# Will this change to a Trainium2 kernel pass its check?

The kernel runs 3 model parts in a row (eva02, sana, gemma270) on the 8 cores of one Trainium2 chip. It is written with Tile and Bass and kept as a source tree under src/, which a build step joins into one file. The check builds it, runs it in the instruction-level simulator with the race detector on, and compares the outputs with a reference. The source before the change passes.

## The change

~~~diff
--- a/src/common/consts.py
+++ b/src/common/consts.py
@@ -29,9 +29,8 @@
         s.dve.wait(s.dve, n)
         for p in (0, 64):
             s.dve.sig(nc.vector.memset(self.first[p:p + 1, :], 1.0))
-        s.uses(self.first)
     def cast(self, s, i):
         s.dve.wait_dma(self.landed[i], 16)
-        s.uses(self.full, self.half, self.small)
+        s.uses(self.full, self.half)
         return s.dve.sig(self.nc.vector.tensor_copy(self.half[:, i], self.full[:, i]))
 
--- a/src/eva02/attention.py
+++ b/src/eva02/attention.py
@@ -17,38 +17,36 @@
     pr.read[6], pr.read[7] = b[0:1], b[1:2]
     pr.scale((K, 0), a)
     pr.scale((Q, 0))
-    pr.part((V, 0), (0, 1), eight)
+    pr.part((K, 1), every, (0, 1, 2, 3, 4))
     pr.turn((K, 0))
     pr.turn((Q, 0))
-    pr.part((V, 0), (2, 3), (0, 1, 2))
+    pr.part((K, 1), every, (5, 6, 7))
     mx.pairs.read = {2: a, 0: pr.read[0] + pr.read[1]}
     for u in ((K, 0), (Q, 0)):
         s.pe.wait(*pr.turned[u])
     mx.unit(0, 0, 2)
-    pr.part((V, 0), (2, 3), (3, 4, 5, 6, 7))
+    pr.scale((K, 1), b)
+    pr.part((Q, 1), every, (0, 1, 2))
     mx.unit(1, 0, 0)
-    pr.part((K, 1), every, (0, 1, 2))
+    pr.part((Q, 1), every, (3, 4))
+    pr.turn((K, 1))
     mx.unit(2, 0, 2)
-    pr.part((K, 1), every, (3, 4, 5))
+    pr.part((Q, 1), every, (5, 6, 7))
+    env.stream.lift("start", s, s.pe, pr.last)
     mx.unit(3, 0, 0)
-    pr.part((K, 1), every, (6, 7))
-    pr.scale((K, 1), b)
-    pr.part((Q, 1), every, (0, 1, 2, 3))
-    pr.turn((K, 1))
-    pr.part((Q, 1), every, (4, 5))
+    pr.part((V, 0), (0, 1), eight)
     s.pe.wait(*pr.turned[K, 1])
     mx.unit(0, 1, 2)
-    pr.part((Q, 1), every, (6, 7))
-    env.stream.lift("start", s, s.pe, pr.last)
+    pr.scale((Q, 1))
+    pr.part((V, 0), (2, 3), eight)
     mx.unit(1, 1, 0)
-    pr.scale((Q, 1))
-    pr.part((V, 1), every, (0, 1, 2))
+    pr.part((V, 1), every, (0, 1))
+    pr.turn((Q, 1))
+    mx.unit(2, 1, 2)
+    pr.part((V, 1), every, (2, 3))
     pr.values(0, 6)
-    mx.unit(2, 1, 2)
-    pr.turn((Q, 1))
-    pr.part((V, 1), every, (3, 4))
     mx.unit(3, 1, 0)
-    pr.part((V, 1), every, (5, 6, 7))
+    pr.part((V, 1), every, (4, 5, 6, 7))
     mx.pairs.read[1] = pr.read[2]
     mx.pairs.read[3] = pr.read[6] + pr.read[7]
 def run(env, s, t):
--- a/src/eva02/layer.py
+++ b/src/eva02/layer.py
@@ -1,4 +1,7 @@
 from src.eva02 import attention, gate, hidden, mlp_in, own_norm
+def load(env, t):
+    with env.lanes.section("e_load") as s:
+        own_norm.load(env, s, t, lambda n: env.ins["eva02_" + n])
 def run(env, t, ex):
     section, g = env.lanes.section, lambda n: env.ins["eva02_" + n]
     with section("e_norm") as s:
--- a/src/eva02/own_norm.py
+++ b/src/eva02/own_norm.py
@@ -5,7 +5,18 @@
 from src.common.warm import spin
 from src.eva02.config import EPS, half
 from src.eva02.tables import expand
-def loads(env, s, t, g):
+def load(env, s, t, g):
+    nc, c = env.nc, env.consts
+    zero = s.pool.sig(nc.gpsimd.memset(t["m_row"][:], 0.0))
+    queues(env, s, t, g)
+    c.start(s)
+    s.pe.wait(s.dve, s.dve.n)
+    spin(nc, s, env.arena, 3, c.ones, t["m_row"][:, 0:512], 1, [(s.pool, zero)])
+    s.pool.wait_dma(env.sem("x3"), 16)
+    s.hold(s.pool, s.pool.sig(nc.gpsimd.memset(t["parts"][:], 0.0)), t["parts"])
+    s.hold(s.pool, zero, t["m_row"])
+    s.reads(t["x4"], t["vrow"], t["angles"], t["x_own"], env.rows.tile, c.full, c.half, c.small, c.first)
+def queues(env, s, t, g):
     nc, c = env.nc, env.consts
     x = lambda i: nc.sync.dma_start(out=t["x4"][:, i], in_=g("x")[i * 128:i * 128 + 128, :]).then_inc(env.sem(f"x{i}"), 16)
     def row(at, n, name):
@@ -54,13 +65,8 @@
         return s.dve, s.dve.sig(self.nc.vector.tensor_scalar(out=out, in0=src, scalar1=m["mv"][:, 1:2], scalar2=m["rs"][:, 0:1], op0=ADD, op1=MULT))
 def run(env, s, t, g):
     nc, ar, c, x = env.nc, env.arena, env.consts, t["x4"]
-    loads(env, s, t, g)
-    c.start(s)
-    zero = s.pool.sig(nc.gpsimd.memset(t["m_row"][:], 0.0))
-    s.hold(s.pool, s.pool.sig(nc.gpsimd.memset(t["parts"][:], 0.0)), t["parts"])
     expand(env, s, t)
-    s.pe.wait(s.dve, s.dve.n)
-    warm = lambda n: spin(nc, s, ar, 3, c.ones, t["m_row"][:, 0:512], n, [(s.pool, zero)])
+    warm = lambda n: spin(nc, s, ar, 3, c.ones, t["m_row"][:, 0:512], n, [])
     norms = {i: RowNorm(env, s, f"e_a{i}", EPS) for i in (0, 2, 3)}
     norms[1] = ActNorm(env, s, "e_a1", EPS, x[:, 1], t["junk"][:])
     pe_read, act_read = {}, {}
@@ -94,14 +100,15 @@
     norms[1].finish()
     s.pe.wait(s.dve, c.cast(s, 0))
     chunk(2, 0)
+    columns(env, s, t)
     turn(0)
+    warm(2)
     chunk(2, 1)
     norms[2].finish()
     evacuate(0)
-    columns(env, s, t)
     gains(env, s, t, range(0, 4))
     turn(1)
-    warm(2)
+    warm(1)
     chunk(3, 0, 1)
     evacuate(1)
     norms[3].finish()
@@ -119,7 +126,7 @@
     added()
     c.cast(s, 1)
     nc.scalar.preload_act_table_set("natural_log_exp_and_others")
-    s.uses(t["m_row"], x, t["xh"], t["junk"], t["x_own"], env.rows.tile, t["angles"], t["vrow"])
+    s.uses(t["m_row"], x, t["xh"], t["junk"], t["angles"], t["vrow"])
 def columns(env, s, t):
     nc, ps = env.nc, env.arena.bank(6)[:, 0:16]
     s.pe.wait_dma(env.sem("vrow"), 32)
--- a/src/eva02/project.py
+++ b/src/eva02/project.py
@@ -1,7 +1,7 @@
 from src.common.ops import FN, MULT
 from src.eva02.config import half
 Q, K, V = 0, 1, 2
-BANK = {(K, 0): 0, (Q, 0): 1, (V, 0): 2, (K, 1): 3, (Q, 1): 2, (V, 1): 3}
+BANK = {(K, 0): 0, (Q, 0): 1, (K, 1): 2, (Q, 1): 3, (V, 0): 2, (V, 1): 3}
 TURN = {(K, 0): 6, (Q, 0): 7, (K, 1): 6, (Q, 1): 7}
 class Projections:
     def __init__(self, env, s, t, gained):
--- a/src/schedule.py
+++ b/src/schedule.py
@@ -42,6 +42,7 @@
     env.stream.then("h_mlp", lambda s: cache.load_values(env, s, t, 0))
     env.stream.then("stats", lambda s: cache.load_values(env, s, t, 1))
     y0, y1 = (Gathered(env, f"y{i}", t[n], w, outs[i]) for i, (n, w) in enumerate((("y", 1024), ("y1", 1152))))
+    eva02_layer.load(env, t)
     with exchange.opened(env.tc, t, [y0.rows, y1.rows]) as cc, env.tc.manual_schedule(engines={mybir.EngineType.Pool}):
         ex = exchange.Exchange(env.tc, cc)
         sana_layer.enter_section(env, t, ex, eva02_layer.run(env, t, ex))
~~~

## Review

The diff splits the e_norm loading into a new section e_load, moves PSUM banks of the projections, and reorders reads. The first question is what own_norm.py does line by line before the change: which tiles, semaphores and waits do loads and the start of run use?

~~~text
$ cat -n src/eva02/own_norm.py | sed -n '1,80p'
1	import concourse.bass as bass
2	from src.common.linear import accumulate
3	from src.common.norm import RowNorm
4	from src.common.ops import ADD, FN, MULT
5	from src.common.warm import spin
6	from src.eva02.config import EPS, half
7	from src.eva02.tables import expand
8	def loads(env, s, t, g):
9	    nc, c = env.nc, env.consts
10	    x = lambda i: nc.sync.dma_start(out=t["x4"][:, i], in_=g("x")[i * 128:i * 128 + 128, :]).then_inc(env.sem(f"x{i}"), 16)
11	    def row(at, n, name):
12	        nc.scalar.dma_start(out=t["vrow"][:, at:at + n], in_=g(name)[:].unsqueeze(0)).then_inc(env.sem("vrow" + "2" * (at >= 2048)), 16)
13	    c.load(nc.scalar, 0)
14	    row(0, 1024, "g_a")
15	    row(1024, 1024, "b_a")
16	    for i, n in enumerate("qkv"):
17	        row(2048 + 128 * i, 128, f"b_{n}")
18	    nc.scalar.preload_act_table_set("abs_reciprocal_sqrt_and_small")
19	    for i in range(3):
20	        x(i)
21	    env.stream.pump(s, 1)
22	    x(3)
23	    env.stream.pump(s, 2)
24	    pid = nc.sync.partition_id()
25	    for i, n in enumerate(("cos", "sin")):
26	        for part in range(2):
27	            first = pid % 2 * 512 if part == 0 else 512 - pid % 2 * 512
28	            src = g(n)[bass.ds(first, 512), :].rearrange("(t p) c -> p t c", p=128)
29	            nc.sync.dma_start(out=t["angles"][:, i, part * 4:part * 4 + 4], in_=src).then_inc(env.sem(f"angles{i}"), 16)
30	    c.load(nc.sync, 1)
31	    nc.sync.dma_start(out=t["x_own"][:], in_=g("x")[bass.ds(pid // 2 * 128, 128), :]).then_inc(env.sem("x_own"), 16)
32	    env.vec_a.load(s, nc.sync, True)
33	    env.rows.load(nc.sync)
34	    env.vec_b.load(s, nc.sync, False)
35	class ActNorm:
36	    def __init__(self, env, s, site, eps, x, junk):
37	        self.nc, self.s, self.m, self.eps, self.x, self.junk = env.nc, s, env.norms[site], env.consts.eps[eps], x, junk
38	        self.width = x.shape[-1]
39	        s.uses(*self.m.values())
40	    def mean(self):
41	        mv = self.m["mv"]
42	        a = self.s.act.sig(self.nc.scalar.activation(out=self.junk, in_=self.x, func=FN.Identity, accum_out=mv[:, 0:1]))
43	        self.s.act.wait(self.s.act, a)
44	        self.minus = self.s.act.sig(self.nc.scalar.mul(mv[:, 1:2], mv[:, 0:1], -1.0 / self.width))
45	    def finish(self):
46	        nc, s, m = self.nc, self.s, self.m
47	        s.act.wait(s.act, self.minus)
48	        a = s.act.sig(nc.scalar.activation(out=self.junk, in_=self.x, func=FN.Square, bias=m["mv"][:, 1:2], scale=1.0, accum_out=m["st"][:, 0:1]))
49	        s.act.wait(s.act, a)
50	        self.ready = s.act.sig(nc.scalar.activation(out=m["rs"][:], in_=m["st"][:, 0:1], func=FN.Abs_reciprocal_sqrt, bias=self.eps, scale=1.0 / self.width))
51	    def apply(self, out, src):
52	        s, m = self.s, self.m
53	        s.dve.wait(s.act, self.ready)
54	        return s.dve, s.dve.sig(self.nc.vector.tensor_scalar(out=out, in0=src, scalar1=m["mv"][:, 1:2], scalar2=m["rs"][:, 0:1], op0=ADD, op1=MULT))
55	def run(env, s, t, g):
56	    nc, ar, c, x = env.nc, env.arena, env.consts, t["x4"]
57	    loads(env, s, t, g)
58	    c.start(s)
59	    zero = s.pool.sig(nc.gpsimd.memset(t["m_row"][:], 0.0))
60	    s.hold(s.pool, s.pool.sig(nc.gpsimd.memset(t["parts"][:], 0.0)), t["parts"])
61	    expand(env, s, t)
62	    s.pe.wait(s.dve, s.dve.n)
63	    warm = lambda n: spin(nc, s, ar, 3, c.ones, t["m_row"][:, 0:512], n, [(s.pool, zero)])
64	    norms = {i: RowNorm(env, s, f"e_a{i}", EPS) for i in (0, 2, 3)}
65	    norms[1] = ActNorm(env, s, "e_a1", EPS, x[:, 1], t["junk"][:])
66	    pe_read, act_read = {}, {}
67	    def chunk(i, *hs):
68	        s.dve.wait_dma(env.sem(f"x{i}"), 16)
69	        for h in hs:
70	            norms[i].chunk(x[:, i, half(h)])
71	    def turn(i):
72	        xh = t["xh"][:, i % 2]
73	        if i > 1:
74	            s.dve.wait(s.pe, pe_read[i - 2])
75	        s.pe.wait(*norms[i].apply(xh, x[:, i]))
76	        tiles = xh.rearrange("t (p k) -> t k p", k=8)
77	        for k in range(8):
78	            if i == 3 and k == 4:
79	                done = s.pe.sig(v)
80	                s.pe.wait(s.act, act_read[2])
~~~

Lines 8 to 63 show the loads, the memsets of m_row and parts and one warm lambda waiting on the Pool count zero. The question now is what the rest of run, columns and gains do: which banks, waits and reads follow?

~~~text
$ cat -n src/eva02/own_norm.py | sed -n '80,159p'
80	                s.pe.wait(s.act, act_read[2])
81	            bank = ar.bank16(i - (i == 3 and k > 3))
82	            v = nc.tensor.transpose(bank[:, k * 128:k * 128 + 128], tiles[:, k], c.ident)
83	        pe_read[i] = s.pe.sig(v)
84	        return done if i == 3 else None
85	    def evacuate(i):
86	        s.act.wait(s.pe, pe_read[i])
87	        act_read[i] = s.act.sig(nc.scalar.copy(t[f"a{i // 2}"][:, i % 2].rearrange("p k c -> p (k c)"), ar.bank16(i)))
88	        if i == 1:
89	            s.hold(s.act, act_read[i], t["a0"], ar.pairs[0])
90	    s.act.wait_dma(env.sem("x1"), 16)
91	    norms[1].mean()
92	    chunk(0, 0, 1)
93	    norms[0].finish()
94	    norms[1].finish()
95	    s.pe.wait(s.dve, c.cast(s, 0))
96	    chunk(2, 0)
97	    turn(0)
98	    chunk(2, 1)
99	    norms[2].finish()
100	    evacuate(0)
101	    columns(env, s, t)
102	    gains(env, s, t, range(0, 4))
103	    turn(1)
104	    warm(2)
105	    chunk(3, 0, 1)
106	    evacuate(1)
107	    norms[3].finish()
108	    added = biases(env, s, t)
109	    turn(2)
110	    evacuate(2)
111	    first = turn(3)
112	    gains(env, s, t, range(4, 8))
113	    flat = t["a1"][:, 1].rearrange("p k c -> p (k c)")
114	    s.act.wait(s.pe, first)
115	    a = s.act.sig(nc.scalar.copy(flat[:, 0:512], ar.bank16(3)[:, 0:512]))
116	    s.dve.wait(s.pe, pe_read[3])
117	    d = s.dve.sig(nc.vector.tensor_copy(flat[:, 512:1024], ar.bank16(2)[:, 512:1024]))
118	    s.hold_all([(s.act, a), (s.dve, d)], t["a1"], ar.pairs[1])
119	    added()
120	    c.cast(s, 1)
121	    nc.scalar.preload_act_table_set("natural_log_exp_and_others")
122	    s.uses(t["m_row"], x, t["xh"], t["junk"], t["x_own"], env.rows.tile, t["angles"], t["vrow"])
123	def columns(env, s, t):
124	    nc, ps = env.nc, env.arena.bank(6)[:, 0:16]
125	    s.pe.wait_dma(env.sem("vrow"), 32)
126	    for i in range(2):
127	        row = t["vrow"][:, i * 1024:i * 1024 + 1024].rearrange("o (p k) -> o k p", k=8)
128	        for k in range(8):
129	            v = nc.tensor.matmul(ps[:, 8 * i + k:8 * i + k + 1], row[:, k], env.consts.ones[0:1, 0:1], start=True, stop=True)
130	    s.dve.wait(s.pe, s.pe.sig(v))
131	    env.gained = s.dve.sig(nc.vector.tensor_copy(t["gain"][:], ps[:, 0:8]))
132	    env.turned = s.dve.sig(nc.vector.tensor_copy(t["bias16"][:], ps[:, 8:16]))
133	def gains(env, s, t, ks):
134	    nc, w = env.nc, env.stream.peek(0)
135	    s.dve.wait(s.dve, env.gained)
136	    s.dve.wait_dma(*env.stream.landed(0))
137	    for k in ks:
138	        n = s.dve.sig(nc.vector.tensor_scalar(out=t["w_gain"][:, 0:2, k, :], in0=w[:, :, k, :], scalar1=t["gain"][:, k:k + 1], scalar2=None, op0=MULT))
139	    if k == 7:
140	        s.hold(s.dve, n, t["w_gain"], t["gain"], env.stream.slot(0))
141	def biases(env, s, t):
142	    nc, ar, loads = env.nc, env.arena, [env.stream.take(s) for _ in range(2)]
143	    s.pe.wait(s.dve, env.turned)
144	    s.pe.wait_dma(env.sem("vrow2"), 48)
145	    for i in range(3):
146	        w, out = loads[0][1][:, i] if i < 2 else loads[1][1], ar.bank(7)[:, i:i + 1]
147	        accumulate(nc, s, out, [(w[:, k, :], t["bias16"][:, k:k + 1]) for k in range(8)], last=False)
148	        v = nc.tensor.matmul(out, t["vrow"][:, 2048 + 128 * i:2176 + 128 * i], env.consts.ones[0:1, 0:1], start=False, stop=True)
149	    p = s.pe.sig(v)
150	    for load, _ in loads:
151	        env.stream.give(s, load, p)
152	    def added():
153	        s.dve.wait(s.pe, p)
154	        s.hold(s.dve, s.dve.sig(nc.vector.tensor_copy(t["bias"][:], ar.bank(7)[:, 0:3])), t["bias"], t["bias16"], ar.pairs[3])
155	    return added
156	def value_gains(env, s, t):
157	    nc, w = env.nc, env.stream.peek(1)
158	    s.dve.wait_dma(*env.stream.landed(1))
159	    for k in range(8):
~~~

The same lines show s.hold and s.uses closing the section. The question here is where in src sections, lanes and the helper s are defined.

~~~text
$ grep -rnE 'def (section|hold|reads|uses|sig|wait|wait_dma|lift|pump|spin|start|bank|then|turn|part|scale|values|unit|expand)\b|^class ' src
src/sana/layer.py:12:    def turn(k):
src/common/rowbias.py:9:class RowBias:
src/common/rowbias.py:19:    def wait(self, s):
src/common/turn.py:2:class Turner:
src/common/norm.py:5:class RowNorm:
src/common/warm.py:1:def spin(nc, s, arena, bank, lhsT, rhs, n, ready):
src/common/outputs.py:2:class Gathered:
src/common/arena.py:9:class Arena:
src/common/arena.py:23:    def bank(self, i):
src/common/stream.py:2:class Load:
src/common/stream.py:5:class Stream:
src/common/stream.py:17:    def then(self, name, load):
src/common/stream.py:19:    def lift(self, name, s, lane, count):
src/common/stream.py:36:    def pump(self, s, upto=None, after=None):
src/common/lanes.py:2:class Lane:
src/common/lanes.py:5:    def sig(self, inst):
src/common/lanes.py:9:    def wait(self, other, n):
src/common/lanes.py:13:    def wait_dma(self, sem, n):
src/common/lanes.py:15:class Section:
src/common/lanes.py:21:    def hold(self, lane, n, *tensors):
src/common/lanes.py:26:    def uses(self, *tensors):
src/common/lanes.py:28:    def reads(self, *tensors):
src/common/lanes.py:40:class Lanes:
src/common/lanes.py:46:    def section(self, name):
src/common/consts.py:10:class Consts:
src/common/consts.py:23:    def start(self, s):
src/common/vectors.py:2:class Vectors:
src/common/env.py:8:class Env:
src/common/exchange.py:6:class Exchange:
src/gemma270/project.py:34:class Value:
src/gemma270/project.py:44:    def scale(self):
src/gemma270/cache.py:9:class Keys:
src/build.py:43:class Module:
src/eva02/mixing.py:6:class Mixing:
src/eva02/tables.py:2:def expand(env, s, t):
src/eva02/project.py:6:class Projections:
src/eva02/project.py:12:    def part(self, u, tiles, ks):
src/eva02/project.py:33:    def scale(self, u, ready=()):
src/eva02/project.py:42:    def turn(self, u):
src/eva02/project.py:53:    def values(self, ch, bank):
(45 lines in all)
~~~

The grep placed Section, hold, uses and reads in src/common/lanes.py; run stores every warm wait on zero and frees t["parts"] through hold. This read asks how lanes.py turns sig, wait, hold, uses, reads and section into counts and critical sections.

~~~text
$ cat -n src/common/lanes.py | sed -n '1,75p'
1	from contextlib import contextmanager
2	class Lane:
3	    def __init__(self, eng, sem):
4	        self.eng, self.sem, self.n, self.seen = eng, sem, 0, {}
5	    def sig(self, inst):
6	        inst.then_inc(self.sem, 1)
7	        self.n += 1
8	        return self.n
9	    def wait(self, other, n):
10	        if n > self.seen.get(id(other), 0):
11	            self.seen[id(other)] = n
12	            self.eng.wait_ge(other.sem, n)
13	    def wait_dma(self, sem, n):
14	        self.eng.wait_ge(sem, n)
15	class Section:
16	    def __init__(self, nc, sems):
17	        self.pe, self.act, self.dve, self.pool = (
18	            Lane(e, s) for e, s in zip((nc.tensor, nc.scalar, nc.vector, nc.gpsimd), sems)
19	        )
20	        self.done, self.all, self.read, self.late, self.norm_read = {}, [], [], [], {}
21	    def hold(self, lane, n, *tensors):
22	        self.done.setdefault((lane.sem, n), []).extend(t[:] for t in tensors)
23	    def hold_all(self, waits, *tensors):
24	        for w in waits:
25	            self.hold(*w, *tensors)
26	    def uses(self, *tensors):
27	        self.all.extend(tensors)
28	    def reads(self, *tensors):
29	        self.read.extend(tensors)
30	    def close(self):
31	        first = max(self.pe.n - 1, 1)
32	        for tensor, given in self.late:
33	            if not given():
34	                self.hold(self.pe, first, tensor)
35	        self.hold(self.dve, 1, *self.read)
36	        lanes = [x for x in (self.pe, self.act, self.dve, self.pool) if x.n]
37	        for x in lanes:
38	            self.hold(x, x.n, *self.all)
39	        return self.done
40	class Lanes:
41	    def __init__(self, tc):
42	        self.tc = tc
43	        self.sets = [[tc.alloc_semaphore(f"{e}{i}") for e in ("pe", "act", "dve", "pool")] for i in range(2)]
44	        self.turn = 0
45	    @contextmanager
46	    def section(self, name):
47	        s = Section(self.tc.nc, self.sets[self.turn])
48	        self.turn ^= 1
49	        done = {}
50	        with self.tc.tile_critical(name=name, done=done):
51	            yield s
52	            done.update(s.close())
~~~

Lines 40 to 52 of lanes.py show two semaphore sets alternating by section, and reads becoming a hold on DVE count 1 (lines 28 and 35); each section builds new Lane objects, whose n starts at 0 (lines 4, 18 and 47). The diff removes s.uses(self.first) from start and self.small from cast. This read asks what Consts.start, cast and load in consts.py write, on which lanes and after which waits.

~~~text
$ cat -n src/common/consts.py | sed -n '1,45p'
1	import numpy as np
2	from src.common.ops import BF16, F32
3	def tables():
4	    t = np.zeros((128, 2, 128), np.float32)
5	    t[:, 0, :] = np.eye(128)
6	    for i in range(0, 128, 2):
7	        t[i + 1, 1, i] = -1.0
8	        t[i, 1, i + 1] = 1.0
9	    return t
10	class Consts:
11	    def __init__(self, tc, arena):
12	        self.nc = tc.nc
13	        self.full = arena.place("tables_f", [128, 2, 128], F32, "consts", 0)
14	        self.half = arena.place("tables_b", [128, 3, 128], BF16, "consts", 1024)
15	        self.small = arena.place("small", [128, 8], F32, "consts", 1792)
16	        self.ident, self.rot, self.ones = (self.half[:, i, :] for i in range(3))
17	        self.first = arena.place("first_rows", [128, 128], BF16, "consts", 6528)
18	        self.eps = {1e-6: self.small[:, 0:1], 1e-5: self.small[:, 1:2]}
19	        self.landed = [tc.alloc_semaphore(f"tables{i}") for i in range(2)]
20	        self.tables = self.nc.inline_tensor(tables(), name="tables")
21	    def load(self, queue, i):
22	        queue.dma_start(out=self.full[:, i], in_=self.tables[:, i, :]).then_inc(self.landed[i], 16)
23	    def start(self, s):
24	        nc = self.nc
25	        for v, ap in self.eps.items():
26	            nc.vector.memset(ap, v)
27	        nc.vector.memset(self.half[:, 2, :], 1.0)
28	        n = s.dve.sig(nc.vector.memset(self.first[:], 0.0))
29	        s.dve.wait(s.dve, n)
30	        for p in (0, 64):
31	            s.dve.sig(nc.vector.memset(self.first[p:p + 1, :], 1.0))
32	        s.uses(self.first)
33	    def cast(self, s, i):
34	        s.dve.wait_dma(self.landed[i], 16)
35	        s.uses(self.full, self.half, self.small)
36	        return s.dve.sig(self.nc.vector.tensor_copy(self.half[:, i], self.full[:, i]))
~~~

consts.py lines 28 to 31 signal DVE three times in start. This read asks how project.py waits before reusing the banks that BANK reassigns.

~~~text
$ cat -n src/eva02/project.py | sed -n '1,75p'
1	from src.common.ops import FN, MULT
2	from src.eva02.config import half
3	Q, K, V = 0, 1, 2
4	BANK = {(K, 0): 0, (Q, 0): 1, (V, 0): 2, (K, 1): 3, (Q, 1): 2, (V, 1): 3}
5	TURN = {(K, 0): 6, (Q, 0): 7, (K, 1): 6, (Q, 1): 7}
6	class Projections:
7	    def __init__(self, env, s, t, gained):
8	        self.env, self.s, self.t, self.gained = env, s, t, gained
9	        self.nc, self.ar, self.c = env.nc, env.arena, env.consts
10	        self.raw, self.scaled, self.rotated, self.turned, self.read = {}, {}, {}, {}, {}
11	        self.w = t["w_gain"]
12	    def part(self, u, tiles, ks):
13	        s, (i, ch) = self.s, u
14	        if tiles[0] == ks[0] == 0:
15	            for w in self.read.get(BANK[u], ()):
16	                s.pe.wait(*w)
17	        if i == V:
18	            s.pe.wait(s.dve, self.gained)
19	        first, end = tiles[0], tiles[-1] + 1
20	        out = self.ar.bank(BANK[u]).rearrange("p (j c) -> p j c", j=4)[:, first:end]
21	        src = self.t["b"][:, first:end] if ch else self.t[f"a{first // 2}"]
22	        for k in ks:
23	            v = self.nc.tensor.matmul(out, self.w[:, i, k, :], src[:, :, k, :], start=first == k == 0, stop=end == 4 and k == 7)
24	        if end == 4 and k == 7:
25	            self._raw(u, v)
26	    def _raw(self, u, last):
27	        nc, s, (i, ch) = self.nc, self.s, u
28	        self.last = s.pe.sig(last)
29	        s.act.wait(s.pe, self.last)
30	        out = self.t["raw"][:, i, half(ch)]
31	        self.raw[u] = s.act.sig(nc.scalar.activation(out=out, in_=self.ar.bank(BANK[u]), func=FN.Identity, bias=self.t["bias"][:, i:i + 1], scale=1.0))
32	        self.read[BANK[u]] = [(s.act, self.raw[u])]
33	    def scale(self, u, ready=()):
34	        nc, s, t, (i, ch), b = self.nc, self.s, self.t, u, len(self.scaled) % 2
35	        for x in ready:
36	            s.dve.wait(*x)
37	        s.dve.wait(s.act, self.raw[u])
38	        if b in self.rotated:
39	            s.dve.wait(s.pe, self.rotated[b])
40	        raw = t["raw"][:, i, half(ch)].unsqueeze(1).to_broadcast([128, 2, 512])
41	        self.scaled[u] = b, s.dve.sig(nc.vector.tensor_tensor(out=t["turn"][:, b], in0=raw, in1=t["trig"][:, :, half(ch)], op=MULT))
42	    def turn(self, u):
43	        nc, s, (i, ch), bank, (b, ready) = self.nc, self.s, u, TURN[u], self.scaled[u]
44	        for w in self.read.get(bank, ()):
45	            s.pe.wait(*w)
46	        s.pe.wait(s.dve, ready)
47	        for j, m in enumerate((self.c.ident, self.c.rot)):
48	            v = nc.tensor.matmul(self.ar.bank(bank), m, self.t["turn"][:, b, j], start=j == 0, stop=j == 1)
49	        self.rotated[b] = s.pe.sig(v)
50	        s.act.wait(s.pe, self.rotated[b])
51	        self.turned[u] = (s.act, s.act.sig(nc.scalar.copy(self.t["qk"][:, i, half(ch)], self.ar.bank(bank))))
52	        self.read[bank] = [self.turned[u]]
53	    def values(self, ch, bank):
54	        nc, s, t = self.nc, self.s, self.t
55	        s.pe.wait(s.act, self.raw[V, ch])
56	        for w in self.read.get(bank, ()):
57	            s.pe.wait(*w)
58	        for j in range(4):
59	            col = ch * 512 + j * 128
60	            v = nc.tensor.transpose(self.ar.bank16(bank)[:, j * 128:j * 128 + 128], t["raw"][:, V, col:col + 128], self.c.ident)
61	        p = s.pe.sig(v)
62	        s.act.wait(s.pe, p)
63	        out = t["val"][:, ch * 4:ch * 4 + 4].rearrange("p a b -> p (a b)")
64	        self.read[bank] = [(s.act, s.act.sig(nc.scalar.copy(out, self.ar.bank16(bank)[:, 0:512])))]
~~~

part lines 14 to 16 make PE wait for the recorded reads of a bank before a projection starts there. With the new BANK and order, V0 waits for K1's raw read of bank 2 and V1 for Q1's of bank 3; K1 and Q1 find no entry. Hazards to follow: bank reuse by V0 and V1, and done values of e_load. This read asks how attention.py issues these parts.

~~~text
$ cat -n src/eva02/attention.py | sed -n '1,80p'
1	from src.eva02.mixing import Mixing
2	from src.eva02.own_norm import value_gains
3	from src.eva02.pairs import Pairs
4	from src.eva02.project import K, Q, V, Projections
5	from src.eva02.scores import Maxima
6	from src.eva02.tables import tables
7	BEHIND = {1: [(4, 1)], 2: [(5, 0)], 3: [(5, 1), (6, 0)], 4: [(6, 1)], 5: [(7, 0)], 6: [(7, 1)]}
8	SCORES = {1: (0, 1), 9: (9, 10), 10: (), 11: (11, 12), 12: (), 13: (13, 14), 14: (), 16: ()}
9	PRODUCTS = {9: (8, 9), 10: (), 11: (10, 11), 12: (), 13: (12, 13), 14: (), 15: (14, 15), 16: ()}
10	def projections(env, s, t, pr, mx):
11	    every, eight = range(4), range(8)
12	    for i in (K, Q):
13	        pr.part((i, 0), (0, 1), eight)
14	    a, b = tables(env, s, t)
15	    for i in (K, Q):
16	        pr.part((i, 0), (2, 3), eight)
17	    pr.read[6], pr.read[7] = b[0:1], b[1:2]
18	    pr.scale((K, 0), a)
19	    pr.scale((Q, 0))
20	    pr.part((V, 0), (0, 1), eight)
21	    pr.turn((K, 0))
22	    pr.turn((Q, 0))
23	    pr.part((V, 0), (2, 3), (0, 1, 2))
24	    mx.pairs.read = {2: a, 0: pr.read[0] + pr.read[1]}
25	    for u in ((K, 0), (Q, 0)):
26	        s.pe.wait(*pr.turned[u])
27	    mx.unit(0, 0, 2)
28	    pr.part((V, 0), (2, 3), (3, 4, 5, 6, 7))
29	    mx.unit(1, 0, 0)
30	    pr.part((K, 1), every, (0, 1, 2))
31	    mx.unit(2, 0, 2)
32	    pr.part((K, 1), every, (3, 4, 5))
33	    mx.unit(3, 0, 0)
34	    pr.part((K, 1), every, (6, 7))
35	    pr.scale((K, 1), b)
36	    pr.part((Q, 1), every, (0, 1, 2, 3))
37	    pr.turn((K, 1))
38	    pr.part((Q, 1), every, (4, 5))
39	    s.pe.wait(*pr.turned[K, 1])
40	    mx.unit(0, 1, 2)
41	    pr.part((Q, 1), every, (6, 7))
42	    env.stream.lift("start", s, s.pe, pr.last)
43	    mx.unit(1, 1, 0)
44	    pr.scale((Q, 1))
45	    pr.part((V, 1), every, (0, 1, 2))
46	    pr.values(0, 6)
47	    mx.unit(2, 1, 2)
48	    pr.turn((Q, 1))
49	    pr.part((V, 1), every, (3, 4))
50	    mx.unit(3, 1, 0)
51	    pr.part((V, 1), every, (5, 6, 7))
52	    mx.pairs.read[1] = pr.read[2]
53	    mx.pairs.read[3] = pr.read[6] + pr.read[7]
54	def run(env, s, t):
55	    pairs = Pairs(s)
56	    pr = Projections(env, s, t, value_gains(env, s, t))
57	    mx, mix = Maxima(env, s, t, pairs), Mixing(env, s, t, pairs)
58	    projections(env, s, t, pr, mx)
59	    mx.prepare(0)
60	    mix.dots(0, 2)
61	    ahead = pairs.free(3)
62	    s.pe.wait(*pr.turned[Q, 1])
63	    p = mx.scores(4, 0, ahead)
64	    pr.values(1, 3)
65	    rows = mx.rows(0, 1)
66	    pairs.read[1] = rows + pr.read[3]
67	    mix.dots(1, 0)
68	    mx.reduce(4, 0, ahead, p)
69	    pairs.rotate((1, 0, 3))
70	    for n in range(1, 17):
71	        if n in (1, 8):
72	            if n == 8:
73	                mix.dots(n)
74	            for w in rows:
75	                s.pe.wait(*w)
76	        for m in SCORES.get(n, (n,)):
77	            mix.scores(m)
78	        for i, half in BEHIND.get(n, ()):
79	            pair = pairs.take()
80	            mx.reduce(i, half, pair, mx.scores(i, half, pair))
~~~

Units take pairs 2 and 0 while banks 2 and 3 hold projections. This read asks which pair, banks, qk halves and lanes Maxima.unit, scores, rows and reduce use in scores.py, since bank 2 now ends with V0 and turn(Q1) moved.

~~~text
$ cat -n src/eva02/scores.py | sed -n '1,75p'
1	from src.common.ops import MAX, MIN, X
2	from src.eva02.config import half as columns
3	ROWS = [slice(0, 64), slice(64, 128)]
4	class Maxima:
5	    def __init__(self, env, s, t, pairs):
6	        self.s, self.t, self.nc, self.ar, self.c, self.pairs = s, t, env.nc, env.arena, env.consts, pairs
7	    def scores(self, i, half, pair):
8	        qk, banks = self.t["qk"], self.ar.pairs[pair]
9	        for h in range(2):
10	            r = ROWS[h]
11	            v = self.nc.tensor.matmul(banks[:, columns(h)], qk[r, 0, i * 128:i * 128 + 128], qk[r, 1, columns(half)], start=True, stop=True)
12	        return self.s.pe.sig(v)
13	    def reduce(self, i, half, pair, p):
14	        s = self.s
15	        s.dve.wait(s.pe, p)
16	        n = s.dve.sig(self.nc.vector.tensor_reduce(out=self.t["max_part"][:, i, half], in_=self.ar.pairs[pair][:].rearrange("p (h c) -> p h c", h=2), axis=X, op=MAX, negate=True))
17	        self.pairs.read[pair] = [(s.dve, n)]
18	    def unit(self, i, half, pair):
19	        self.reduce(i, half, pair, self.scores(i, half, self.pairs.free(pair)))
20	    def prepare(self, ch):
21	        nc, s, t = self.nc, self.s, self.t
22	        i4 = slice(ch * 4, ch * 4 + 4)
23	        s.dve.wait(s.dve, s.dve.n)
24	        out = t["max_neg"][:, :, i4].rearrange("p h i -> p i h")
25	        self.ready = s.dve.sig(nc.vector.tensor_tensor(out=out, in0=t["max_part"][:, i4, 0], in1=t["max_part"][:, i4, 1], op=MIN))
26	    def rows(self, ch, pair):
27	        nc, s, t = self.nc, self.s, self.t
28	        self.pairs.free(pair)
29	        s.pe.wait(s.dve, self.ready)
30	        ps = self.ar.bank(2 * pair)
31	        for h in range(2):
32	            for j in range(4):
33	                v = nc.tensor.matmul(ps[h * 64:h * 64 + 1, j * 128:j * 128 + 128], t["max_neg"][:, h, ch * 4 + j:ch * 4 + j + 1], self.c.ident, start=True, stop=True)
34	        p = s.pe.sig(v)
35	        c5 = columns(ch)
36	        s.dve.wait(s.pe, p)
37	        s.act.wait(s.pe, p)
38	        n = s.dve.sig(nc.vector.tensor_copy(t["m_row"][0:1, c5], ps[0:1, :]))
39	        a = s.act.sig(nc.scalar.copy(t["m_row"][64:65, c5], ps[64:65, :]))
40	        self.pairs.read[pair] = [(s.dve, n), (s.act, a)]
41	        return self.pairs.read[pair]
~~~

Units read only qk Q half 0 and the K half already turned. This read asks what Vectors.load does with its section lanes, since it moves into e_load.

~~~text
$ cat -n src/common/vectors.py | sed -n '1,60p'
1	from src.common.ops import BF16, F32
2	class Vectors:
3	    def __init__(self, tc, arena, name, at, entries, overlap=False):
4	        self.nc, self.arena, self.entries, self.overlap, self.col, n = tc.nc, arena, entries, overlap, {}, 0
5	        for key, vec in entries:
6	            self.col[key] = n
7	            n += -(-vec.shape[0] // 128)
8	        self.n = n
9	        self.rows = arena.place(name + "_rows", [128, 128], BF16, "consts", at + 512)
10	        self.cols = arena.place(name + "_cols", [128, 128], F32, "consts", at)
11	        self.landed, self.total = tc.alloc_semaphore(name), 0
12	    def load(self, s, queue, clear):
13	        if clear:
14	            queue.wait_ge(s.dve.sem, s.dve.sig(self.nc.vector.memset(self.rows[:], 0.0)))
15	        s.uses(self.rows)
16	        for key, vec in self.entries:
17	            at, full = self.col[key], vec.shape[0] // 128
18	            if full:
19	                queue.dma_start(out=self.rows[at:at + full, :], in_=vec[0:full * 128].rearrange("(k p) -> k p", p=128)).then_inc(self.landed, 16)
20	                self.total += 16
21	            if vec.shape[0] % 128 and self.overlap:
22	                queue.dma_start(out=self.rows[at + full:at + full + 1, :], in_=vec[vec.shape[0] - 128:].unsqueeze(0)).then_inc(self.landed, 16)
23	                self.total += 16
24	            elif vec.shape[0] % 128:
25	                queue.dma_start(out=self.rows[at + full:at + full + 1, 0:vec.shape[0] % 128], in_=vec[full * 128:].unsqueeze(0)).then_inc(self.landed, 16)
26	                self.total += 16
27	    def transpose(self, s, ident, ready, bank, lane=None):
28	        lane = lane or s.dve
29	        s.pe.wait_dma(self.landed, self.total)
30	        s.pe.wait(s.dve, ready)
31	        ps = self.arena.bank16(bank)[:, 0:self.n]
32	        n = s.pe.sig(self.nc.tensor.transpose(ps, self.rows[0:self.n, :], ident[0:self.n, 0:self.n]))
33	        lane.wait(s.pe, n)
34	        self.ready = lane.sig(self.nc.scalar.copy(self.cols[:, 0:self.n], ps) if lane is s.act else self.nc.vector.tensor_copy(self.cols[:, 0:self.n], ps))
35	        s.hold(lane, self.ready, self.rows, self.cols)
36	        return self.ready
37	    def __call__(self, key, k=0):
38	        return self.cols[:, self.col[key] + k:self.col[key] + k + 1]
~~~

Vectors aside, x_own and rows.tile leave the e_norm list and lie under DVE count 1 of e_load. This grep asks where eva02 waits for the x_own semaphore and rows, and how layer.py orders the sections and exchange of b.

~~~text
$ grep -rnE 'x_own|rows\.wait|section\(|to_partner|vec_a\.(turn|wait|load|cols)|gained|\.stream\.settle|swap\(|gather\(' src/eva02
src/eva02/layer.py:4:    with section("e_norm") as s:
src/eva02/layer.py:6:    ex.to_partner(*((f"h{i}", t["b"][:, 2 * i:2 * i + 2], t[f"a{i}"][:]) for i in range(2)))
src/eva02/layer.py:7:    with section("e_attention") as s:
src/eva02/layer.py:9:    ex.swap("mix", t["own"][:], t["mix"][:])
src/eva02/layer.py:10:    env.stream.settle()
src/eva02/layer.py:11:    with section("e_out") as s:
src/eva02/layer.py:13:    ex.to_partner(("h_mlp", t["h2T_par"][:], t["h2T"][:]))
src/eva02/layer.py:14:    env.stream.settle()
src/eva02/layer.py:15:    with section("e_gate") as s:
src/eva02/layer.py:17:    ex.to_partner(("stats", t["stat_par"][:], t["stat"][:]))
src/eva02/layer.py:18:    env.stream.settle()
src/eva02/layer.py:19:    with section("e_down") as s:
src/eva02/layer.py:21:    ex.to_partner(("part", t["part_in"][:], t["part_out"][:]))
src/eva02/layer.py:22:    env.stream.settle()
src/eva02/project.py:7:    def __init__(self, env, s, t, gained):
src/eva02/project.py:8:        self.env, self.s, self.t, self.gained = env, s, t, gained
src/eva02/project.py:18:            s.pe.wait(s.dve, self.gained)
src/eva02/plan.py:14:    "x_own": ([128, 1024], BF16, "work", 39936),
src/eva02/hidden.py:73:    s.reads(env.consts.half, env.vec_a.cols)
src/eva02/own_norm.py:31:    nc.sync.dma_start(out=t["x_own"][:], in_=g("x")[bass.ds(pid // 2 * 128, 128), :]).then_inc(env.sem("x_own"), 16)
src/eva02/own_norm.py:32:    env.vec_a.load(s, nc.sync, True)
src/eva02/own_norm.py:122:    s.uses(t["m_row"], x, t["xh"], t["junk"], t["x_own"], env.rows.tile, t["angles"], t["vrow"])
src/eva02/own_norm.py:131:    env.gained = s.dve.sig(nc.vector.tensor_copy(t["gain"][:], ps[:, 0:8]))
src/eva02/own_norm.py:135:    s.dve.wait(s.dve, env.gained)
src/eva02/mlp_in.py:9:    env.rows.wait(s)
src/eva02/mlp_in.py:10:    s.pe.wait_dma(env.sem("x_own"), 16)
src/eva02/mlp_in.py:18:        nc.tensor.matmul(out, c.ident, t["x_own"][:, cols], start=False, stop=False)
src/eva02/mlp_in.py:19:    env.stream.lift("mix", s, s.pe, spin(nc, s, ar, 5, c.ident, t["x_own"][:, 0:512], 11, []))
src/eva02/mlp_in.py:50:    s.uses(t["own"], t["x_own"], t["xh_m"], t["b_gu"])
src/eva02/mlp_in.py:51:    s.reads(env.consts.half, env.vec_a.cols, env.rows.tile)
~~~

The x_own and rows readers wait on their own semaphores at mlp_in.py lines 9 and 10. vectors.py line 14 signals DVE in Vectors.load, which queues calls before c.start, so DVE count 1 of e_load precedes the eps and ones memsets that s.reads lists. This read asks whether RowNorm in norm.py makes ACT wait on DVE before reading eps.

~~~text
$ cat -n src/common/norm.py | sed -n '1,45p'
1	from src.common.ops import F32, FN, MULT, SUB
2	def scratch(arena, name, at):
3	    p = lambda n, w, o: arena.place(f"{name}_{n}", [128, w], F32, "consts", at + o)
4	    return {"st": p("st", 36, 0), "mv": p("mv", 2, 160), "rs": p("rs", 1, 192)}
5	class RowNorm:
6	    def __init__(self, env, s, site, eps):
7	        self.site = site
8	        self.nc, self.s, self.m, self.eps, self.n = env.tc.nc, s, env.norms[site], env.consts.eps[eps], 0
9	        s.uses(*self.m.values())
10	        s.reads(env.consts.small)
11	    def chunk(self, src, *ready):
12	        i, self.n = self.n, self.n + 1
13	        for w in ready:
14	            self.s.dve.wait(*w)
15	        if i == 0 and self.s.norm_read.get(self.site):
16	            self.s.dve.wait(*self.s.norm_read[self.site])
17	        self.last = self.s.dve.sig(self.nc.vector.bn_stats(out=self.m["st"][:, 6 * i:6 * i + 6], in_=src))
18	        return self.last
19	    def finish(self):
20	        nc, s, m = self.nc, self.s, self.m
21	        s.dve.wait(s.dve, self.last)
22	        a = s.dve.sig(nc.vector.bn_aggr(out=m["mv"][:], in_=m["st"][:, 0:6 * self.n]))
23	        s.act.wait(s.dve, a)
24	        self.ready = s.act.sig(nc.scalar.activation(out=m["rs"][:], in_=m["mv"][:, 1:2], func=FN.Abs_reciprocal_sqrt, bias=self.eps, scale=1.0))
25	    def apply(self, out, src):
26	        s, m = self.s, self.m
27	        s.dve.wait(s.act, self.ready)
28	        s.norm_read[self.site] = (s.act, self.ready)
29	        return s.dve, s.dve.sig(self.nc.vector.tensor_scalar(out=out, in0=src, scalar1=m["mv"][:, 0:1], scalar2=m["rs"][:, 0:1], op0=SUB, op1=MULT))
~~~

norm.py line 23 makes ACT wait for DVE before its first eps read. The BANK change ends with pairs.read[1] from V0's raw read and rows writing bank 2 of pair 1. Both rows and unit call Pairs.free before their matmuls. This read asks how pairs.py takes, frees and rotates pairs, so that the new read[1] and read[3] entries can be followed.

~~~text
$ cat -n src/eva02/pairs.py | sed -n '1,40p'
1	class Pairs:
2	    def __init__(self, s):
3	        self.s, self.read, self.order, self.n = s, {}, (), 0
4	    def free(self, pair):
5	        for w in self.read.get(pair, ()):
6	            self.s.pe.wait(*w)
7	        return pair
8	    def rotate(self, order):
9	        self.order, self.n = order, 0
10	    def take(self):
11	        self.n += 1
12	        return self.free(self.order[(self.n - 1) % len(self.order)])
~~~

layer.py lines 4 to 7 keep the order e_norm, to_partner of b, e_attention; pairs.py lines 5 and 6 wait for every recorded reader of a pair. Both answers fit the new order. Left open is how Tile treats bank 3, which e_load does not list. The question is whether the changed kernel passes the check.

## Verdict

1. The change moves loads and memsets into e_load before the collective, reorders projections and exchanges banks.
2. Banks: part (project.py 14-16) makes V0 wait for K1's raw read of bank 2, and V1 for Q1's of bank 3. Turns wait through read[6] and read[7] (44). pairs.read[1] is now V0's raw read, which pairs.py 5 awaits; rows writes bank 2 and values(1, 3) waits for V1's.
3. Units read Q half 0 and turned K halves (scores.py 11); attention.py 39 waits for K1. Q1 is awaited at line 62.
4. K1 needs b earlier, but to_partner (layer.py 6) precedes attention, so no cycle appears.
5. The heaviest risk: s.reads means DVE count 1, and vectors.py 14 takes that count before the eps, ones and first memsets. PE waits for the full DVE count in e_load before ones and first are read. ACT first reads eps after norm.py 23 waits for a later DVE instruction. It comes out ordered.
6. x_own and rows have their own waits (mlp_in.py 9-10).
7. Open: e_load leaves PSUM pair 1 unlisted.

Forecast: passes.

## The check

~~~text
tile_stack_eva02_sana_gemma270.py: 48 modules, 2159 lines
Relative error of output 0 in the simulator: 4.937e-03
Relative error of output 1 in the simulator: 4.374e-03
Relative error of output 2 in the simulator: 5.852e-03
1 passed
~~~

## What the pass rests on

The check printed 1 passed, with relative errors of at most 5.852e-03. The lines do not show which wait carries that. This grep asks what the library and its stubs say of RaceCondition and whether PSUM accesses count there.

~~~text
$ grep -rnE 'RaceCondition|race_detector|RaceDetector|detect_race' lib/concourse
(library or docs, not printed)
~~~

A candidate is the bank 3 wait of V1 in part. This read asks whether projections in the changed attention.py places any other ACT wait between the raw read of Q1 and the first matmul of V1.

~~~text
$ cat -n src/eva02/attention.py | sed -n '10,56p'
10	def projections(env, s, t, pr, mx):
11	    every, eight = range(4), range(8)
12	    for i in (K, Q):
13	        pr.part((i, 0), (0, 1), eight)
14	    a, b = tables(env, s, t)
15	    for i in (K, Q):
16	        pr.part((i, 0), (2, 3), eight)
17	    pr.read[6], pr.read[7] = b[0:1], b[1:2]
18	    pr.scale((K, 0), a)
19	    pr.scale((Q, 0))
20	    pr.part((K, 1), every, (0, 1, 2, 3, 4))
21	    pr.turn((K, 0))
22	    pr.turn((Q, 0))
23	    pr.part((K, 1), every, (5, 6, 7))
24	    mx.pairs.read = {2: a, 0: pr.read[0] + pr.read[1]}
25	    for u in ((K, 0), (Q, 0)):
26	        s.pe.wait(*pr.turned[u])
27	    mx.unit(0, 0, 2)
28	    pr.scale((K, 1), b)
29	    pr.part((Q, 1), every, (0, 1, 2))
30	    mx.unit(1, 0, 0)
31	    pr.part((Q, 1), every, (3, 4))
32	    pr.turn((K, 1))
33	    mx.unit(2, 0, 2)
34	    pr.part((Q, 1), every, (5, 6, 7))
35	    env.stream.lift("start", s, s.pe, pr.last)
36	    mx.unit(3, 0, 0)
37	    pr.part((V, 0), (0, 1), eight)
38	    s.pe.wait(*pr.turned[K, 1])
39	    mx.unit(0, 1, 2)
40	    pr.scale((Q, 1))
41	    pr.part((V, 0), (2, 3), eight)
42	    mx.unit(1, 1, 0)
43	    pr.part((V, 1), every, (0, 1))
44	    pr.turn((Q, 1))
45	    mx.unit(2, 1, 2)
46	    pr.part((V, 1), every, (2, 3))
47	    pr.values(0, 6)
48	    mx.unit(3, 1, 0)
49	    pr.part((V, 1), every, (4, 5, 6, 7))
50	    mx.pairs.read[1] = pr.read[2]
51	    mx.pairs.read[3] = pr.read[6] + pr.read[7]
52	def run(env, s, t):
53	    pairs = Pairs(s)
54	    pr = Projections(env, s, t, value_gains(env, s, t))
55	    mx, mix = Maxima(env, s, t, pairs), Mixing(env, s, t, pairs)
56	    projections(env, s, t, pr, mx)
~~~

The stubs name RaceCondition, with PsumBankConflict as a kind of it, and between Q1's last part at line 34 and the start of V1 at line 43 the new order shows no PE wait on an ACT count later than turned[K, 1] at line 38, apart from part's own. The question is whether the check fails when V1 alone skips its bank 3 wait in part.

In part, project.py lines 14 to 16, V1 waits on PE for the ACT activation that reads Q1 out of bank 3, which V1 overwrites. The other PE waits placed between Q1's last part (line 34) and V1 are for turned[K, 1], an ACT count issued before Q1's raw read, for DVE reductions up to unit(3, 0, 0), issued before scale(Q1), and for V0's K1 read. Without the wait nothing orders that ACT read against V1's first matmul, so the race detector should report the two accesses, even if simulated timing keeps the values right.

~~~diff
--- a/src/eva02/project.py
+++ b/src/eva02/project.py
@@ -11,7 +11,7 @@
         self.w = t["w_gain"]
     def part(self, u, tiles, ks):
         s, (i, ch) = self.s, u
-        if tiles[0] == ks[0] == 0:
+        if tiles[0] == ks[0] == 0 and u != (V, 1):
             for w in self.read.get(BANK[u], ()):
                 s.pe.wait(*w)
         if i == V:
~~~

Data race: the build should succeed and the run should raise RaceCondition, likely on pair1, between the PE matmul of V1 into bank 3 and the ACT activation reading Q1 from bank 3.

~~~text
tile_stack_eva02_sana_gemma270.py: 48 modules, 2159 lines
E   concourse.bass_interp.WorkerRaceCondition: Worker process crashed during simulation: 1 (exit code 1), 2 (exit code 1), 3 (exit code 1), 4 (exit code 1), 6 (exit code 1), 7 (exit code 1), 8 (exit code 1)
E   Worker 1 raised bass_rust.PsumBankConflict: PSUM bank conflict (core 0): PE WRITE(pair1) and the earlier Activation READ(pair1) both use PSUM bank 3, partitions 0-31, and nothing orders them: the earlier instruction is Activation instruction #26 and engine PE is only synchronized with Activation instructions through #25. Two engines may not access one 2048-byte PSUM bank within the same 32-partition quadrant at the same time, reads included and whether or not their bytes overlap (here partitions 0-127 on Activation and 0-127 on PE): the bank is one single-ported RAM per partition and the hardware does not arbitrate. On trn2 the NEFF runs to completion and NRT reports TRAINIUM_NC_ERROR_TYPE_PSUM_COLLISION (NRT_EXEC_COMPLETED_WITH_ERR, code 1004), a colliding read can return corrupted data and a colliding Activation or DVE write is mostly dropped; measured for every pairing of a PE write, an Activation read or write and a DVE read or write in one block, clean across quadrants and across banks. Order the two with a semaphore wait, or put them on different banks. (neuron-cc's schedul
E   Prior Instruction I-2182 : ACT Activation wait:S[pe0]>=15 out=[dt.bfloat16@timed_kernel/raw_147_set+512:[[3072, 128], [1, 512]]] in=[dt.float32@pair1_set+512:[[1024, 128], [1, 512]], dt.float32@timed_kernel/bias_157_set:[[3, 128], [1, 1]], 1, 0] func=ActivationFunctionType.Identity  update:S[act0]++1 layer=timed_kernel
E   Current Instruction I-2259 :  PE Matmult out=[dt.float32@pair1_set+512:[[1024, 128], [1, 512]]] in=[dt.bfloat16@timed_kernel/b_187_set:[[4096, 128], [1024, 4], [1, 128]], dt.bfloat16@timed_kernel/w_gain_151_set+2048:[[3072, 128], [1, 128]]] start_tensor_calc=True stop_tensor_calc=False tile_size=(128, 128) tile_position=(0, 0)  layer=timed_kernel
E   Prior READ AP: PhysicalAccessPattern(ap=[[1024, 128], [1, 512]], offset=512, dtype=dt.float32, dynamic_ap_info=None, memref='pair1', memsetref='pair1_set', shape_register=None, bass_ap=None)
E   Current WRITE AP: PhysicalAccessPattern(ap=[[1024, 128], [1, 512]], offset=512, dtype=dt.float32, dynamic_ap_info=None, memref='pair1', memsetref='pair1_set', shape_register=None, bass_ap=None)
E   Prior Instruction Traceback:
E     File "test_sim_stack_eva02_sana_gemma270.py", line 1161, in test_tile_stack_eva02_sana_gemma270
E       _rtest()
E     File "test_sim_stack_eva02_sana_gemma270.py", line 867, in test_tile_stack_eva02_sana_gemma270
E       _ret = tile_stack_eva02_sana_gemma270_kernel(tc, ins, outs)
E     File "src/main.py:17, in tile_stack_eva02_sana_gemma270_kernel
E       schedule__run(common_env__Env(tc, common_arena__Arena(tc.nc, ctx), ins), outs)
E     File "src/schedule.py:48, in schedule__run
E       sana_layer__enter_section(env, t, ex, eva02_layer__run(env, t, ex))
E     File "src/eva02/layer.py:11, in eva02_layer__run
E       eva02_attention__run(env, s, t)
E     File "src/eva02/attention.py:56, in eva02_attention__run
E       eva02_attention__projections(env, s, t, pr, mx)
E     File "src/eva02/attention.py:34, in eva02_attention__projections
E       pr.part((eva02_project__Q, 1), every, (5, 6, 7))
E     File "src/eva02/project.py:25, in part
E       self._raw(u, v)
E     File "src/eva02/project.py:31, in _raw
E       self.raw[u] = s.act.sig(nc.scalar.activation(out=out, in_=self.ar.bank(eva02_project__BANK[u]), func=common_ops__FN.Identity, bias=self.t["bias"][:, i:i + 1], scale=1.0))
E   Current Instruction Traceback:
E     File "test_sim_stack_eva02_sana_gemma270.py", line 1161, in test_tile_stack_eva02_sana_gemma270
E       _rtest()
E     File "test_sim_stack_eva02_sana_gemma270.py", line 867, in test_tile_stack_eva02_sana_gemma270
E       _ret = tile_stack_eva02_sana_gemma270_kernel(tc, ins, outs)
E     File "src/main.py:17, in tile_stack_eva02_sana_gemma270_kernel
E       schedule__run(common_env__Env(tc, common_arena__Arena(tc.nc, ctx), ins), outs)
E     File "src/schedule.py:48, in schedule__run
E       sana_layer__enter_section(env, t, ex, eva02_layer__run(env, t, ex))
E     File "src/eva02/layer.py:11, in eva02_layer__run
E       eva02_attention__run(env, s, t)
E     File "src/eva02/attention.py:56, in eva02_attention__run
E       eva02_attention__projections(env, s, t, pr, mx)
E     File "src/eva02/attention.py:43, in eva02_attention__projections
E       pr.part((eva02_project__V, 1), every, (0, 1))
E     File "src/eva02/project.py:23, in part
E       v = self.nc.tensor.matmul(out, self.w[:, i, k, :], src[:, :, k, :], start=first == k == 0, stop=end == 4 and k == 7)
E   (The other workers' errors are in this exception's `raised`, and on stderr.)
1 failed
~~~

## Why

The change moves Q1 into PSUM bank 3, where V1 follows it (BANK in src/eva02/project.py). Before V1's first matmul, part makes PE wait, through read[3], for the ACT activation in _raw that reads Q1 there. With that wait taken from V1 alone, the run raised PsumBankConflict: PE's write to pair1 met the earlier Activation read #26, with PE synchronized only through #25. This bears out that wait alone; the runs do not isolate e_load's counts, its unlisted bank 3 or the moved lift.

To carry away: before V1 started in bank 3, PE had waited for an ACT count at or past the read of the previous projection there, by turned[K, 1] before the change and by part's wait in the version that passed; the changed order without that wait failed.

Read before the verdict: src/eva02/own_norm.py:1-80, src/eva02/own_norm.py:80-159, src/common/lanes.py:1-75, src/common/consts.py:1-45, src/eva02/project.py:1-75, src/eva02/attention.py:1-80, src/eva02/scores.py:1-75, src/common/vectors.py:1-60, src/common/norm.py:1-45, src/eva02/pairs.py:1-40.
